# Will this change to a Trainium2 kernel pass its check?

The kernel runs 4 model parts in a row (eva02, gmlpl, whispd, pythia410) on the 8 cores of one Trainium2 chip. It is written with Tile and Bass and kept as a source tree under src/, which a build step joins into one file. The check builds it, runs it in the instruction-level simulator with the race detector on, and compares the outputs with a reference. The source before the change passes.

## The change

~~~diff
--- a/src/pythia410/cache.py
+++ b/src/pythia410/cache.py
@@ -22,8 +22,8 @@
             done.append(s.dve(nc.vector.tensor_copy(dst, ps)))
     s.keep(done, p.kt, *env.arena.homes(banks))
     return done
-def clear(env, p):
-    env.nc.gpsimd.memset(p.qd[:], 0.0)
+def clear(env, s, p):
+    s.keep(s.dve(env.nc.vector.memset(p.qd[:], 0.0)), p.qd)
 def tables(env, p):
     nc, n = env.nc, c.ROT
     both = [c.B, 2, 2, n]
--- a/src/schedule.py
+++ b/src/schedule.py
@@ -115,31 +115,31 @@
         m.gather(w.mix[:], STATS)
     down.rest(env.fill)
     enter = Enter(env, g, k, gb)
-    with meet(env, "a", gb.rows[0][:], w.pays[:]) as m:
+    with meet(env, "a", gb.rows[0][:], w.pays[:], eb.land[:, 2:3, :]) as m:
         norm = OwnNorm(env, gb)
         eva.finish(env, k, e, "b", 2, norm)
         whisp.cross_enter(env, k, w, lambda s: norm.apply(s, eb.out, None))
         m.gather(gb.xn[0][:], SPREAD, a=16)
         whisp.cross_attend(env, k, w)
         m.scatter(w.pay[:], "R (S a) n -> S a R n", a=wc.OWN)
+        m.scatter(eb.part[:, 2:3, :], a=16)
     wload.output_weights(env, w, stream, "co", after=w.mixt)
     pload.keys(env, q, stream, pcache.CHUNKS[3:])
     pload.down(env, q, stream, 1)
     pload.attention_weights(env, q, stream, after=w.pays)
-    with meet(env, "a", w.xn[:], gb.st_all[:], eb.land[:, 2:3, :]) as m:
+    with meet(env, "a", w.xn[:], gb.st_all[:]) as m:
         whisp.join(env, k, w, enter)
         m.gather(w.xn2[:], whisp.TO_ALL)
         m.gather(gb.st_rows[:], STATS)
-        m.scatter(eb.part[:, 2:3, :], a=16)
     pload.up(env, q, stream, after=w.xn)
     pload.values(env, q, stream, 1)
     pload.bias_rows(env, q, stream)
     gmlp.store(env, ga)
     eva.columns(env, k, q.cols)
-    pythia.turn_keys(env, k, q, pcache.CHUNKS[:3], warmers=3)
-    pcache.clear(env, q)
+    pythia.turn_keys(env, k, q, pcache.CHUNKS[:3])
+    eva.finish_rest(env, k, e, 1)
     with meet(env, "a", w.land[:, 0, :], w.y[:]) as m:
-        whisp.feed_forward(env, k, w)
+        whisp.feed_forward(env, k, w, lambda s: pcache.clear(env, s, q))
         m.scatter(w.pd[:], whisp.TO_OWNERS, a=wc.OWN)
         whisp.seed_finish(env, k, w)
         gmlp.norm_gate(env, k, g, "b")
@@ -147,7 +147,6 @@
         whisp.finish(env, k, w)
         m.gather(w.y2own[:], whisp.TO_ALL)
     pload.values(env, q, stream, 0, after=w.y)
-    eva.finish_rest(env, k, e, 1)
     pcache.tables(env, q)
     GmlpPieces(env, g, k, gb).output(env.fill)
     eva.pieces(env, 3)
--- a/src/whispd/steps.py
+++ b/src/whispd/steps.py
@@ -67,10 +67,10 @@
         other.out(s, 5, other.stats(s))
         s.keep(t, p.xn2)
         s.keep(low, a.pairs[0])
-def feed_forward(env, k, p, idle=0):
+def feed_forward(env, k, p, beside):
     with Section(env, "whisp_ffn") as s:
-        warm(env, s, k, idle)
         ready = turn(env, s, p, k, p.xn, p.ht, (4, 6), "g_m", "b_m", None)
+        beside(s)
         warm(env, s, k, 3)
         s.keep(s.now("pe"), p.xn)
         prime(env, s, k, Act.Gelu_apprx_tanh)
~~~

## Review

The change moves eva's scatter of eb.part into the earlier meet, moves eva.finish_rest ahead of the whisp feed-forward meet, and turns pcache.clear into a DVE step beside it. What is the unchanged order in lines 60 to 139 of src/schedule.py?

~~~text
$ cat -n src/schedule.py | sed -n '60,139p'
60	    wload.attention_weights(env, w, stream)
61	    with meet(env, "b", eb.land[:]) as m:
62	        eva.attend(env, pipe)
63	        m.scatter(eb.part[:], a=16)
64	    with meet(env, "a", ea.st_all[:]) as m:
65	        eva.gate_and_sums(env, k, e, 2)
66	        m.gather(ea.st_rows[:], STATS)
67	    eva.low(env, e, "a")
68	    with meet(env, "b", eb.rows[0][:]) as m:
69	        eva.own_norm(env, k, e, "b", 2)
70	        m.gather(eb.xn[0][:], SPREAD, a=16)
71	    eva.pieces(env, 3, (7, 6, 0))
72	    gload.wout(env, g, stream, after=eb.rows[0])
73	    with meet(env, "a", ea.land[:]) as m:
74	        eva.down(env, k, e, "a")
75	        m.scatter(ea.part[:], a=16)
76	    eva.gate_and_seeds(env, k, e, 1)
77	    with meet(env, "a", *[r[:] for r in ga.rows], env.y0[0:2]) as m:
78	        eva.finish(env, k, e, "a", 1, OwnNorm(env, ga))
79	        for part in ga.xn:
80	            m.gather(part[:], SPREAD, a=16)
81	        m.gather(ea.out[:], TO_DRAM, a=16)
82	    last = LastSlot(env, e, k, eb, 0)
83	    with meet(env, "b", eb.st_all[:]) as m:
84	        eva.gate(env, k, e, "b", [1], (0, 2))
85	        eva.gate_last(env, last)
86	        gmlp.ahead(env, k, g)
87	        eva.finish_last(env, last)
88	        m.gather(eb.st_rows[:], STATS)
89	    with meet(env, "a", ga.st_all[:]) as m:
90	        gmlp.project_in(env, k, g, "a", main=False)
91	        m.gather(ga.st_rows[:], STATS)
92	    wenter.residual_rows(env, w)
93	    eva.store(env, ea)
94	    wload.ffn_weights(env, w, stream)
95	    wload.output_weights(env, w, stream, "o", after=ga.st_all)
96	    pload.down(env, q, stream, 0)
97	    gmlp.project_main(env, k, g, "a")
98	    eva.collect_hidden(env, k, e, "b")
99	    down = EvaPieces(env, e, k, eb)
100	    down.down(env.fill)
101	    with meet(env, "a", w.land[:, 0, :], ga.land[:], w.xb[:], env.y1[0:2], eb.land[:, 0:2, :], w.mg[:]) as m:
102	        gmlp.mix(env, k, g, lambda s: normalize(env, s, eb, None))
103	        m.scatter(g.part3[:], whisp.TO_OWNERS, a=wc.OWN)
104	        gmlp.partials(env, k, g)
105	        m.scatter(ga.part[:], a=16)
106	        whisp.enter_rows(env, k, w, g.bout, 1)
107	        m.gather(w.y1[:], whisp.TO_ALL)
108	        eva.pieces(env, 2, (7, 5))
109	        gmlp.finish(env, k, g, "a", ea.out, 1)
110	        m.gather(ga.out[:], TO_DRAM, a=16)
111	        pload.keys(env, q, stream, pcache.CHUNKS[:3], after=w.xb)
112	        whisp.self_norm(env, k, w)
113	        m.scatter(eb.part[:, 0:2, :], a=16)
114	        whisp.self_attend(env, k, w)
115	        m.gather(w.mix[:], STATS)
116	    down.rest(env.fill)
117	    enter = Enter(env, g, k, gb)
118	    with meet(env, "a", gb.rows[0][:], w.pays[:]) as m:
119	        norm = OwnNorm(env, gb)
120	        eva.finish(env, k, e, "b", 2, norm)
121	        whisp.cross_enter(env, k, w, lambda s: norm.apply(s, eb.out, None))
122	        m.gather(gb.xn[0][:], SPREAD, a=16)
123	        whisp.cross_attend(env, k, w)
124	        m.scatter(w.pay[:], "R (S a) n -> S a R n", a=wc.OWN)
125	    wload.output_weights(env, w, stream, "co", after=w.mixt)
126	    pload.keys(env, q, stream, pcache.CHUNKS[3:])
127	    pload.down(env, q, stream, 1)
128	    pload.attention_weights(env, q, stream, after=w.pays)
129	    with meet(env, "a", w.xn[:], gb.st_all[:], eb.land[:, 2:3, :]) as m:
130	        whisp.join(env, k, w, enter)
131	        m.gather(w.xn2[:], whisp.TO_ALL)
132	        m.gather(gb.st_rows[:], STATS)
133	        m.scatter(eb.part[:, 2:3, :], a=16)
134	    pload.up(env, q, stream, after=w.xn)
135	    pload.values(env, q, stream, 1)
136	    pload.bias_rows(env, q, stream)
137	    gmlp.store(env, ga)
138	    eva.columns(env, k, q.cols)
139	    pythia.turn_keys(env, k, q, pcache.CHUNKS[:3], warmers=3)
~~~

Lines 60 to 139 of src/schedule.py show the unchanged order, with down.rest at 116 ahead of both meets. Hazards: eb.part slot 2 unwritten, meet's collective order, finish_rest's banks, the ordering around p.qd. What do the whisp steps around feed_forward touch, in src/whispd/steps.py?

~~~text
$ cat -n src/whispd/steps.py | sed -n '28,107p'
28	def cross_enter(env, k, p, beside):
29	    with Section(env, "whisp_cross_in") as s:
30	        seed_rows(env, s, Halves(env.arena, 0, c.T, 384), [(k.ones[:, :c.T], p.brow[0]), (k.ident[:c.T, :c.T], p.xb)])
31	        warm(env, s, k, 3)
32	        s.keep(self_attention.turn_mix(env, s, p, k, 5), p.mixt)
33	        s.keep(s.now("pe"), p.brow[0], p.xb, k.ones, env.arena.pairs[0])
34	        beside(s)
35	def cross_attend(env, k, p):
36	    a = env.arena
37	    with Section(env, "whisp_cross") as s:
38	        ps = Halves(a, 0, c.T, 384)
39	        ticks = back(env, s, ps, p.mixt, p.wo, None)
40	        s.keep(ticks[-1], p.mixt, p.wo)
41	        t = norm_sum(env, s, p.ln[1], ps, ticks, p.hi, p.xn)
42	        env.fill.put(s, 2, (7, 5))
43	        ready = turn(env, s, p, k, p.xn, p.ht, (4, 6), "g_c", "b_c", t)
44	        low = low_part(env, s, ps, p.hi, p.lo)
45	        s.keep(ready, p.xn)
46	        prime(env, s, k, Act.Exp)
47	        qs, = heads_t(env, s, p, p.ht, ready, (p.q, p.wcq, (2, 3), "b_cq", 0.125, None))
48	        s.keep(s.now("pe"), p.wcq, p.ht)
49	        cross_attention.attend(env, s, p, k, [qs, low, ready])
50	def join(env, k, p, other):
51	    a = env.arena
52	    with Section(env, "whisp_join") as s:
53	        prime(env, s, k, Act.Exp)
54	        env.fill.put(s, 2, (7, 6))
55	        ps = Halves(a, 0, c.OWN, 384)
56	        mine = k.own[c.OWN][:]
57	        seed_rows(env, s, ps, [(k.ones[:, :c.OWN], p.brow[1]), (mine, p.hi), (mine, p.lo)])
58	        def beside():
59	            prime(env, s, k, Act.Gelu_apprx_tanh)
60	            env.fill.put(s, 2, (7, 6))
61	        u = cross_attention.weigh(env, s, p, 4, cross_attention.join(env, s, p, k, beside))
62	        ticks = back(env, s, ps, p.cmixt, p.wco, u)
63	        s.keep(ticks[-1], p.cmixt, p.wco, p.brow[1], p.hi, p.lo, k.own[c.OWN], k.ones)
64	        t = norm_sum(env, s, p.ln[2], ps, ticks, p.oh, p.xn2)
65	        env.fill.put(s, len(env.fill.left), (6, 7))
66	        low = low_part(env, s, ps, p.oh, p.ol)
67	        other.out(s, 5, other.stats(s))
68	        s.keep(t, p.xn2)
69	        s.keep(low, a.pairs[0])
70	def feed_forward(env, k, p, idle=0):
71	    with Section(env, "whisp_ffn") as s:
72	        warm(env, s, k, idle)
73	        ready = turn(env, s, p, k, p.xn, p.ht, (4, 6), "g_m", "b_m", None)
74	        warm(env, s, k, 3)
75	        s.keep(s.now("pe"), p.xn)
76	        prime(env, s, k, Act.Gelu_apprx_tanh)
77	        hid = ffn.up(env, s, p, (0, 1, 2), ready)
78	        warm(env, s, k, 2)
79	        ffn.down_partial(env, s, p, 2, hid, ready)
80	        s.keep(hid, env.arena.pairs[0], env.arena.pairs[1])
81	def seed_finish(env, k, p):
82	    with Section(env, "whisp_seed") as s:
83	        eye = k.ident[:c.OWN, :c.OWN]
84	        t = seed_rows(env, s, Halves(env.arena, 0, c.OWN, 384), [(k.ones[:, :c.OWN], p.brow[2]), (eye, p.oh), (eye, p.ol)])
85	        s.keep(t, p.oh, p.ol, p.brow[2], k.ident, k.ones, env.arena.pairs[0])
86	def finish(env, k, p):
87	    with Section(env, "whisp_out") as s:
88	        ps = Halves(env.arena, 0, c.OWN, 384)
89	        ticks = add_rows(env, s, k, ps, p.land, 1, c.OWN)
90	        s.keep(ticks[-1], p.land, k.picks[c.OWN][0])
91	        copy_halves(env, s, ps, ticks, p.y2own)
92	def store(env, p):
93	    env.nc.sync.dma_start(out=env.outs[2][:, :], in_=p.y[:])
~~~

The lines show fill pieces issued inside whisp_cross (2, line 42) and whisp_join (2, 2, then the rest, lines 54, 60, 65), so eb.part slot 2 may be written after the moved scatter. For EvaPieces (schedule.py 99), how many pieces does rest add in src/eva02/pieces.py, and who writes part slots?

~~~text
$ cat -n src/eva02/pieces.py | sed -n '1,45p'
1	from concourse.mybir import ActivationFunctionType as Act
2	from src.common.section import wait
3	from src.eva02 import config as c
4	class Pieces:
5	    def __init__(self, env, p, k, w):
6	        self.env, self.nc, self.p, self.k, self.w = env, env.nc, p, k, w
7	    def down(self, fill):
8	        for j in range(c.FFK):
9	            fill.add(lambda s, bank, j=j: self.turn_hidden(s, bank, j))
10	        for i in range(self.w.n - 1):
11	            for h in range(2):
12	                fill.add(lambda s, bank, i=i, h=h: self.down_half(s, bank, i, h), needs=i + h == 0)
13	    def rest(self, fill):
14	        for h in range(2):
15	            fill.add(lambda s, bank, h=h: self.down_half(s, bank, self.w.n - 1, h))
16	    def turn_hidden(self, s, bank, j):
17	        nc, p, w = self.nc, self.p, self.w
18	        ps = self.env.arena.bank16(bank, w.n * 128, c.FFW)
19	        for i in range(w.n):
20	            tr = nc.tensor.transpose(ps[:, i * 128:(i + 1) * 128], w.hid[:, i, j * c.FFW:(j + 1) * c.FFW], self.k.ident[:])
21	        t = s.pe(tr)
22	        yield
23	        wait(nc.scalar, t)
24	        u = s.act(nc.scalar.activation(out=w.hidt[:, j, :], in_=ps, func=Act.Identity, scale=p.cols2("g_hid", j), bias=p.cols2("b_hid", j)))
25	        s.keep(t, w.hid, self.k.ident)
26	        s.keep(u, w.hidt, p.cols2.cols)
27	        return u
28	    def down_half(self, s, bank, i, h):
29	        nc, p, w, cols = self.nc, self.p, self.w, slice(h * 512, (h + 1) * 512)
30	        ps = self.env.arena.bank(bank)
31	        for j in range(c.FFK):
32	            mm = nc.tensor.matmul(ps, lhsT=w.hidt[:, j, i * 128:(i + 1) * 128], rhs=p.wdown[:, j, cols], start=j == 0, stop=j == c.FFK - 1)
33	        t = s.pe(mm)
34	        yield
35	        wait(nc.scalar, t)
36	        u = s.act(nc.scalar.copy(w.part[:, i, cols], ps))
37	        s.keep(t, w.hidt, p.wdown)
38	        s.keep(u, w.part)
39	        return u
~~~

src/eva02/pieces.py lines 13 to 15 queue the last tile's two halves into Fill, and line 36 writes w.part with the scalar engine when the piece runs. Enter is built after them. How does Meeting in src/common/exchange.py pair destinations with semaphores?

~~~text
$ cat -n src/common/exchange.py | sed -n '1,60p'
1	from contextlib import contextmanager
2	from src.common.env import GROUPS
3	SCATTER = "R (S a) b n -> S (R a) b n"
4	SPREAD = "R (b a) n -> S (R a) b n"
5	STATS = "R p f -> S p R f"
6	class Meeting:
7	    def __init__(self, cc, dsts):
8	        self.cc, self.left = cc, list(zip(dsts, cc.sems))
9	    def send(self, src, **word):
10	        dst, sem = self.left.pop(0)
11	        inc = self.cc.remote_dma_broadcast_einops(dst, src, remote_sem=sem, **word)
12	        self.cc.wait_inc(sem, inc, acquire=[dst])
13	    def gather(self, src, pattern, **sizes):
14	        self.send(src, repeat=pattern, sizes=sizes or None)
15	    def scatter(self, src, pattern=SCATTER, **sizes):
16	        self.send(src, rearrange=pattern, sizes=sizes)
17	@contextmanager
18	def meet(env, stream, *dsts):
19	    with env.tc.collective(replica_groups=GROUPS, shared_outs=list(dsts), sems=len(dsts), stream=stream) as cc:
20	        yield Meeting(cc, dsts)
~~~

exchange.py lines 6 to 12 pop destinations in call order, so gather to gb.rows, scatter to w.pays and scatter to eb.land match the new lists. Where does src/eva02/plan.py put part and land of wave b?

~~~text
$ cat -n src/eva02/plan.py | sed -n '1,80p'
1	from src.common.arena import F32
2	from src.common.columns import Columns
3	from src.common.norm import NormBuffers, STATS
4	from src.eva02 import config as c
5	class Plan:
6	    def __init__(self, env, k):
7	        a, s = env.arena, env.src
8	        t = a["front"].take
9	        self.x = [t(f"e_x{i}", [128, c.D]) for i in range(c.SLOTS)]
10	        self.xn = [t(f"e_xn{i}", [128, c.D]) for i in range(c.SLOTS)]
11	        self.ht = t("e_ht", [128, c.KT, c.TOKENS])
12	        self.wk, self.wq, self.wv = (t(f"e_w{n}", [128, c.KT, c.COLS]) for n in "kqv")
13	        self.cs = t("e_cs", [128, 2, c.SLOTS, 32])
14	        self.csx = t("e_csx", [128, 2, c.SLOTS, 128])
15	        self.ga16 = t("e_ga16", [128, 2, c.KT])
16	        self.ga = t("e_ga", [128, 2, c.KT], F32)
17	        self.raw = t("e_rawk", [128, c.TOKENS])
18	        self.ln1 = [NormBuffers(a["front"], f"e_ln1_{i}", 128, c.D, k.power) for i in range(c.SLOTS)]
19	        self.turnsin = [t("e_turnsin0", [128, c.TOKENS])]
20	        a["front"].rewind()
21	        self.wgu = t("e_wgu", [128, c.KT, 2, c.FF])
22	        self.wdown = t("e_wdown", [c.FFW, c.FFK, c.D])
23	        t = a["main"].take
24	        self.brow = [None, t("e_brow1", [1, c.D])]
25	        self.bgu = t("e_bgu", [1, 2, c.FF])
26	        self.silu = [t(f"e_silu{i}", [128, c.FF]) for i in range(2)]
27	        vec = [(n, s("eva02_" + n), 128) for n in ("g_m", "b_m")] + [(n, s("eva02_" + n), c.FFW) for n in ("g_hid", "b_hid")]
28	        self.cols2 = Columns(env, a["main"], "e2", 6, vec)
29	        env.main_free = a["main"].at
30	        self.brow[0] = t("e_brow0", [1, c.D])
31	        self.cos = t("e_cos", [128, c.TOKENS])
32	        self.sin = t("e_sin", [128, c.TOKENS])
33	        self.rot = t("e_rot", [128, 128])
34	        self.turnsin.append(t("e_turnsin1", [128, 384]))
35	        self.bq8 = t("e_bq8", [128, 1], F32)
36	        self.kk = t("e_kk", [128, c.TOKENS])
37	        self.v = t("e_v", [128, c.SLOTS, c.COLS])
38	        self.neg = [t(f"e_neg{i}", [128, 1], F32) for i in range(2)]
39	        self.sum = [t(f"e_sum{i}", [128, 1], F32) for i in range(2)]
40	        self.p = [t(f"e_p{i}", [128, c.TOKENS]) for i in range(2)]
41	        self.pt = [t(f"e_pt{i}", [128, c.TOKENS]) for i in range(2)]
42	        self.wo = t("e_wo", [128, c.D])
43	        self.w = {w: Wave(env, a["wave_" + w], k, w) for w in c.WAVES}
44	        self.cols = Columns(env, a["main"], "e", 6, [(n, s("eva02_" + n), 128) for n in ("b_q", "b_k", "b_v")])
45	class Wave:
46	    def __init__(self, env, zone, k, w):
47	        t, n, own = zone.take, len(c.WAVES[w]), c.own_rows(w)
48	        self.name, self.slots, self.own, self.n = w, c.WAVES[w], own, n
49	        self.land = t(f"e_land_{w}", [128, n, c.D])
50	        parts, width = range(c.PARTS[w]), c.D // c.PARTS[w]
51	        self.rows = [t(f"e_rows{i}_{w}", [128, n, width]) for i in parts]
52	        self.ht = t(f"e_ht2_{w}", [128, c.KT, n * 128])
53	        self.part = t(f"e_part_{w}", [128, n, c.D])
54	        self.raw = t(f"e_raw_{w}", [128, n * 128])
55	        self.q = t(f"e_q_{w}", [128, n * 128])
56	        self.mixt = t(f"e_mixt_{w}", [128, n * 128])
57	        self.xo = t(f"e_xo_{w}", [own, c.D])
58	        self.x1 = t(f"e_x1_{w}", [own, c.D], F32)
59	        self.xn = [t(f"e_xn2{i}_{w}", [own, width]) for i in parts]
60	        self.ln = NormBuffers(zone, f"e_ln2_{w}", own, c.D, k.power)
61	        self.hid = t(f"e_hid_{w}", [128, n, c.FF])
62	        self.hst = t(f"e_hst_{w}", [128, n, STATS], F32)
63	        self.st_rows = t(f"e_str_{w}", [n * STATS, 128], F32)
64	        self.st_all = t(f"e_sta_{w}", [n * STATS, 8, 128], F32)
65	        self.mv = t(f"e_mv_{w}", [128, n, 2], F32)
66	        self.hidt = t(f"e_hidt_{w}", [c.FFW, c.FFK, n * 128])
67	        self.out = env.arena["link"].take(f"e_out_{w}", [own, c.D])
~~~

eva02/plan.py lines 49 to 67 place land first in the wave zone, then rows, ht2, part; eb is in wave_b. Which gb tiles overlie eb.land or eb.part in src/gmlpl/plan.py?

~~~text
$ cat -n src/gmlpl/plan.py | sed -n '1,70p'
1	from concourse import bass
2	from src.common.arena import F32
3	from src.common.columns import Columns
4	from src.common.norm import NormBuffers, STATS
5	from src.gmlpl import config as c
6	class Plan:
7	    def __init__(self, env, k):
8	        a, s = env.arena, env.src
9	        t = a["front"].take
10	        env.gmlp_weights = a["front"].at
11	        self.win = t("g_win", [128, c.KT, 2, c.CH])
12	        self.wout = t("g_wout", [128, c.CK, c.D])
13	        at = a["front"].at
14	        self.wpos = t("g_wpos", [128, c.TILES, c.TOKENS])
15	        env.gmlp_positions = at, a["front"].at
16	        self.wt = t("g_wt", [128, c.TILES, c.TOKENS])
17	        self.gs = t("g_gs", [128, c.CH])
18	        self.bs = t("g_bs", [128, c.CH])
19	        self.v = [t(f"g_v{i}", [128, c.CH]) for i in range(c.TILES)]
20	        t = a["link"].take
21	        self.bv = t("g_bv", [1, c.CH])
22	        self.bpos = t("g_bpos", [1, c.TOKENS])
23	        self.bout = t("g_bout", [1, c.D])
24	        me = env.rank_on(env.nc.sync)
25	        vec = [(n, s("gmlpl_" + n + "0"), 128) for n in ("g_a", "b_a")]
26	        vec += [("b_u", env.ins["gmlpl_b_in0"][bass.ds(me * c.CH, c.CH)], 128)]
27	        self.cols = Columns(env, a["link"], "g", 6, vec)
28	        for w in c.WAVES:
29	            a["wave_" + w].rewind()
30	        self.w = {w: Wave(env, a["wave_" + w], k, w) for w in c.WAVES}
31	        self.part3 = a["wave_a"].take("g_part3", [96, c.D])
32	class Wave:
33	    def __init__(self, env, zone, k, w):
34	        t, n = zone.take, len(c.WAVES[w])
35	        self.name, self.tiles, self.n = w, c.WAVES[w], n
36	        self.tokens = slice(self.tiles[0] * 128, self.tiles[-1] * 128 + 128)
37	        self.part = t(f"g_part_{w}", [128, n, c.D])
38	        parts, width = range(c.PARTS[w]), c.D // c.PARTS[w]
39	        self.xn = [t(f"g_xn{i}_{w}", [c.OWN, width]) for i in parts]
40	        self.out = t(f"g_out_{w}", [c.OWN, c.D])
41	        self.ln = NormBuffers(zone, f"g_ln_{w}", c.OWN, c.D, k.power)
42	        self.rows = [t(f"g_rows{i}_{w}", [128, n, width]) for i in parts]
43	        self.ht = t(f"g_ht_{w}", [128, c.KT, n * 128])
44	        self.land = t(f"g_land_{w}", [128, n, c.D])
45	        self.u = t(f"g_u_{w}", [128, c.CK, n * 128])
46	        self.vst = t(f"g_vst_{w}", [128, n, STATS], F32)
47	        self.st_rows = t(f"g_str_{w}", [n * STATS, 128], F32)
48	        self.st_all = t(f"g_sta_{w}", [n * STATS, 8, 128], F32)
49	        self.mv = t(f"g_mv_{w}", [128, n, 2], F32)
~~~

gmlpl/plan.py lines 37 to 42 place part, then xn, in the rewound wave_b, so gb.xn[0] may overlie eb.land slot 2, where the moved scatter lands, in the same meet in which cross_enter writes gb.xn[0]. What widths, wave tuples, PARTS and take rule fix both offsets?

~~~text
$ grep -rnE '^(D|WAVES|PARTS|OWN|TILES|SLOTS|FFK|KT|FF|FFW|CH|CK|TOKENS|[A-Z, ]+) = |def own_rows|def take|def rewind|self\.at\b|def homes|def bank' src
src/gmlpl/config.py:2:D = 768
src/gmlpl/config.py:3:KT = D // 128
src/gmlpl/config.py:4:CH = 384
src/gmlpl/config.py:5:CK = CH // 128
src/gmlpl/config.py:6:INNER = 3072
src/gmlpl/config.py:7:TILES = 4
src/gmlpl/config.py:8:TOKENS = 128 * TILES
src/gmlpl/config.py:9:EPS = 1e-5
src/gmlpl/config.py:10:WAVES = {"a": (0, 1), "b": (2, 3)}
src/gmlpl/config.py:11:OWN = 32
src/gmlpl/config.py:12:PARTS = {"a": 2, "b": 1}
src/gmlpl/config.py:13:SHARDS = {"gmlpl_g_s0": (ALL8,), "gmlpl_b_s0": (ALL8,), "gmlpl_w_out0": (ALL8, None)}
src/gmlpl/output.py:22:def own_rows(env, s, p, k, w, x, pair):
src/schedule.py:33:ZONES = (("const", 1792), ("front", 43520), ("main", 22528), ("wave_a", 33920), ("wave_b", 44288), ("side", 58496), ("link", 8192))
src/schedule.py:34:ORDERED = {mybir.EngineType.PE, mybir.EngineType.Activation, mybir.EngineType.DVE, mybir.EngineType.Pool}
src/common/norm.py:4:STATS = 6
src/common/warm.py:2:BANK = 7
src/common/arena.py:3:WIDTH = {BF16: 2, F32: 4, U8: 1}
src/common/arena.py:4:BASE = 16512
src/common/arena.py:5:TOP = 229312
src/common/arena.py:6:HOME = (0, 0, 1, 1, 2, 2, 3, 4)
src/common/arena.py:9:        self.nc, self.name, self.start, self.end, self.at, self.high = nc, name, start, end, start, start
src/common/arena.py:10:    def take(self, name, shape, dtype=BF16):
src/common/arena.py:15:        assert self.at + size <= self.end, f"zone {self.name}: {name} needs {size} bytes, {self.end - self.at} left"
src/common/arena.py:16:        tensor = self.nc.alloc_sbuf_tensor_at(name, list(shape), dtype, offset=self.at)
src/common/arena.py:17:        self.at += size
src/common/arena.py:18:        self.high = max(self.high, self.at)
src/common/arena.py:20:    def rewind(self, to=None):
src/common/arena.py:21:        self.at = self.start if to is None else to
src/common/arena.py:35:    def homes(self, banks):
src/common/arena.py:37:    def bank(self, i, n=512, rows=128):
src/common/arena.py:39:    def bank16(self, i, n=1024, rows=128):
src/common/stream.py:1:RING = 12
src/common/env.py:4:CORES = 8
src/common/env.py:5:GROUPS = [list(range(CORES))]
src/common/env.py:6:AX = mybir.AxisListType
src/common/exchange.py:3:SCATTER = "R (S a) b n -> S (R a) b n"
src/common/exchange.py:4:SPREAD = "R (b a) n -> S (R a) b n"
src/common/exchange.py:5:STATS = "R p f -> S p R f"
src/whispd/config.py:3:D = 768
(97 lines in all)
~~~

The list gives gmlp D 768, OWN 32, wave b of 2 tiles and 1 part, and take advances by size (arena.py 10 to 18), but the eva lines were cut. What are D, SLOTS, WAVES, PARTS, FFK and own_rows in src/eva02/config.py?

~~~text
$ cat -n src/eva02/config.py | sed -n '1,40p'
1	ORDER = (1, 2, 3, 4, 0)
2	SLOTS = len(ORDER)
3	TOKENS = 128 * SLOTS
4	D = 1024
5	KT = D // 128
6	HEADS = 2
7	HD = 64
8	COLS = HEADS * HD
9	FF = 336
10	FFK, FFW = 3, 112
11	EPS = 1e-6
12	PARTS = {"a": 2, "b": 1}
13	WAVES = {"a": (0, 1), "b": (2, 3, 4)}
14	ALL8 = ("core_a", "core_b", "hbm")
15	SHARDS = {
16	    "eva02_w_q": (None, ALL8), "eva02_w_k": (None, ALL8), "eva02_w_v": (None, ALL8),
17	    "eva02_b_q": (ALL8,), "eva02_b_k": (ALL8,), "eva02_b_v": (ALL8,),
18	    "eva02_w_o": (ALL8, None),
19	    "eva02_w_gate": (None, ALL8), "eva02_w_up": (None, ALL8), "eva02_b_gate": (ALL8,), "eva02_b_up": (ALL8,),
20	    "eva02_g_hid": (ALL8,), "eva02_b_hid": (ALL8,), "eva02_w_down": (ALL8, None),
21	}
22	def own_rows(wave):
23	    return 16 * len(WAVES[wave])
~~~

Config gives eva D 1024: eb.land slot 2 is bytes 4096 to 6144 of wave_b, and gb.xn[0] is 3072 to 4608 (2 x 768 x 2, then 768 x 2), so 4096 to 4608 are shared. Which lines of lib/concourse/tile.py hold the collective's entry, shared_outs and wait_inc rules?

~~~text
$ grep -rnE 'shared_outs|acquire=|def collective|def wait_inc|def remote_dma_broadcast|ready_to_receive|synchronizes' lib/concourse/tile.py
(library or docs, not printed)
~~~

That grep pointed to lib/concourse/tile.py, the class text near 615 to 690, wait_inc at 727 and the builder from 2266 on. Where does src/gmlpl/enter.py's OwnNorm write gb.xn[0]?

~~~text
$ cat -n src/gmlpl/enter.py | sed -n '1,50p'
1	from src.common.norm import row_apply_parts, row_stats
2	from src.gmlpl import config as c
3	class OwnNorm:
4	    def __init__(self, env, w):
5	        self.env, self.w = env, w
6	    def stats(self, s, sums, ticks, home):
7	        sums = [(sums[0][:c.OWN], ticks[0]), (sums[1][:c.OWN, :c.D - 512], ticks[1])]
8	        self.section, self.ready = s, row_stats(self.env, s, self.w.ln, sums, c.EPS)
9	        s.keep(self.w.ln.read, home)
10	        return self.w.ln.read
11	    def apply(self, s, x, ready):
12	        ready = [self.ready, ready] if s is self.section else None
13	        s.keep(row_apply_parts(self.env, s, self.w.ln, self.w.xn, x[:c.OWN], ready), x)
~~~

enter.py line 13 writes gb.xn through row_apply_parts inside whisp_cross_in, after the new meet has opened. Does src/whispd/steps.py 8 to 27 drain Fill ahead of down.rest, so that whisp_cross takes the two rest pieces?

~~~text
$ cat -n src/whispd/steps.py | sed -n '8,27p'
8	from src.whispd.block import back, heads_t, low_part, norm_sum, turn
9	TO_OWNERS = "R (S a) n -> S (R a) n"
10	TO_ALL = "R a n -> S (R a) n"
11	def enter_rows(env, k, p, bias, pair, idle=0):
12	    with Section(env, "whisp_enter") as s:
13	        warm(env, s, k, idle)
14	        enter.own_rows(env, s, p, k, bias, pair)
15	def self_norm(env, k, p):
16	    with Section(env, "whisp_norm") as s:
17	        t = row_norm(env, s, [p.ln[0]], [(p.xb[:], p.xn[:], None)], c.EPS)
18	        s.keep(t, p.xb, p.xn)
19	        env.fill.put(s, len(env.fill.left), (7, 5))
20	def self_attend(env, k, p):
21	    with Section(env, "whisp_self") as s:
22	        ready = turn(env, s, p, k, p.xn, p.ht, (4, 6), "g_a", "b_a", None)
23	        warm(env, s, k, 2)
24	        s.keep(ready, p.xn)
25	        prime(env, s, k, Act.Exp)
26	        got = self_attention.project(env, s, p, k, ready)
27	        self_attention.attend(env, s, p, k, *got)
~~~

steps.py line 19 drains Fill in self_norm, before down.rest queues the last halves at schedule.py 116, so line 42 takes both halves ahead of the moved scatter. For the overlap, what do lines 2414 to 2493 of lib/concourse/tile.py, in the builder, do with the shared APs at the ready signal?

~~~text
$ cat -n lib/concourse/tile.py | sed -n '2414,2493p'
(library or docs, not printed)
~~~

Lines 2480 to 2492 of tile.py put the shared APs in the release list of the first, high-priority ready signal, except where the groups are HBM pairs, which the group of 8 here is not; the lines read there hold no refusal of a later local write. The open items are finish_rest's body, the ordering around p.qd, and the detector's exact report. Does the check report the race on the 512 shared bytes of wave_b?

## Verdict

1. The change moves the eb.part slot 2 scatter into the meet of schedule.py 118, moves finish_rest ahead of feed-forward, and makes clear a DVE memset.
2. Source ready: self_norm drains Fill (whispd/steps.py 19), rest then queues two halves (schedule.py 116, pieces.py 13-15), and whisp_cross takes two (line 42) before the scatter. Closed.
3. Pairing: exchange.py 10 pops destinations in order; both new lists match. Closed.
4. Bytes of wave_b: e_land_b comes first, 1024 x 2 bytes per slot, so slot 2 is 4096 to 6144. gmlpl/plan.py 29 rewinds; g_part_b is 2 x 768 x 2 = 3072, so gb.xn[0] is 3072 to 4608. Shared: 4096 to 4608.
5. Before, the slot was released by the next meet (schedule.py 129), opened after the gather of gb.xn[0]. Now the ready signal releases it at 118 (tile.py 2482-2487), before cross_enter writes gb.xn[0] (enter.py 13) and the gather reads it. A faster peer may then scatter into these bytes; wait_inc acquires the slot only afterwards, and no line read makes a peer's scatter wait for this core's gather. This weighs most: a data race.
6. Tile's ordering of p.qd's memset was not read. Open, likely harmless. The body of finish_rest and its pair 1 are open, likely harmless.

Forecast: data race.

## The check

~~~text
tile_stack_eva02_gmlpl_whispd_pythia410.py: 50 modules, 2734 lines
E   concourse.bass_interp.WorkerRaceCondition: Worker process crashed during simulation: 1 (exit code 1), 3 (exit code 1), 4 (exit code 1), 5 (exit code 1), 7 (exit code 1), 8 (exit code 1)
E   Worker 1 raised bass_rust.RaceCondition: Multi-core race on timed_kernel/e_land_b_192: prior op issued by core 0, current op issued by core 1 (detected on core 0)
E   WRITE(timed_kernel/e_land_b_192) without proper synchronization with prior op READ(timed_kernel/g_xn0_b_246) that updates DMAHOSTGEN1_88 to 128, but this WRITE only waited on DMAHOSTGEN1_88 >= 112. The prior op reads the source of core 0's remote-DMA group 29: 8 of 8 directions arrived; core 0 semaphore 119: arrival value 46, this WRITE is ordered after 32; core 2 semaphore 119: arrival value 46, this WRITE is ordered after 32; core 4 semaphore 119: arrival value 46, this WRITE is ordered after 32; core 3 semaphore 119: arrival value 46, this WRITE is ordered after 32; core 1 semaphore 119: arrival value 46, this WRITE is ordered after 48; core 6 semaphore 119: arrival value 46, this WRITE is ordered after 32; core 7 semaphore 119: arrival value 46, this WRITE is ordered after 32; core 5 semaphore 119: arrival value 46, this WRITE is ordered after 32 (semaphore values counted in increments since the start of the program).
E   Prior Instruction I-2459 :  PL RemoteDMABroadcastHostgenTriggerAnt wait:S[monotonic_255]>=R[Pool_monotonic_255_cnt] out=[dt.bfloat16@timed_kernel/g_rows0_b_250_set:[[1536, 128], [1, 1536]]] in=[dt.bfloat16@timed_kernel/g_xn0_b_246_set:[[768, 32], [1, 768]]] contiguous_bytes=1536 remote_sem=119 remote_sem_name=collective_2_88 local_sem_update=SyncUpdate(sync_type='semaphore', id=128, ant_name='DMAHOSTGEN1_88', update_mode='sem-add-imm', update_value=16, update_reg=None) src_stride_d=0 src_stride_i=4194304 src_stride_j=262144 dst_stride_s=4194304 dst_stride_i=1536 dst_stride_j=262144 dim_i=2 dim_j=16 dst_shared=False cce=0 cce_dtype=0 replica_group_size=8 port_peer_only=False  layer=timed_kernel
E   Current Instruction I-2635 :  PL RemoteDMABroadcastHostgenTriggerAnt wait:S[DMAHOSTGEN1_88]>=128 out=[dt.bfloat16@timed_kernel/e_land_b_192_set+2048:[[3072, 128], [1, 1024]]] in=[dt.bfloat16@timed_kernel/e_part_b_195_set+2048:[[3072, 128], [1, 1024]]] contiguous_bytes=2048 remote_sem=121 remote_sem_name=collective_4_88 local_sem_update=SyncUpdate(sync_type='semaphore', id=130, ant_name='DMAHOSTGEN3_88', update_mode='sem-add-imm', update_value=16, update_reg=None) src_stride_d=4194304 src_stride_i=262144 src_stride_j=0 dst_stride_s=4194304 dst_stride_i=262144 dst_stride_j=0 dim_i=16 dim_j=1 dst_shared=False cce=0 cce_dtype=0 replica_group_size=8 port_peer_only=False  layer=timed_kernel
E   Prior READ AP: PhysicalAccessPattern(ap=[[768, 16], [12288, 2], [1, 768]], offset=0, dtype=dt.bfloat16, dynamic_ap_info=None, memref='timed_kernel/g_xn0_b_246', memsetref='timed_kernel/g_xn0_b_246_set', shape_register=None, bass_ap=None)
E   Current WRITE AP: PhysicalAccessPattern(ap=[[3072, 16], [1, 1024]], offset=51200, dtype=dt.bfloat16, dynamic_ap_info=None, memref='timed_kernel/e_land_b_192', memsetref='timed_kernel/e_land_b_192_set', shape_register=None, bass_ap=None)
E   Shadow view of prior READ:1525
E   Shadow view of current WRITE:1725
E   Prior Instruction Traceback:
E     File "test_sim_stack_eva02_gmlpl_whispd_pythia410.py", line 1161, in test_tile_stack_eva02_gmlpl_whispd_pythia410
E       _rtest()
E     File "test_sim_stack_eva02_gmlpl_whispd_pythia410.py", line 867, in test_tile_stack_eva02_gmlpl_whispd_pythia410
E       _ret = tile_stack_eva02_gmlpl_whispd_pythia410_kernel(tc, ins, outs)
E     File "src/main.py:9, in tile_stack_eva02_gmlpl_whispd_pythia410_kernel
E       schedule__run(tc, ins, outs)
E     File "src/schedule.py:179, in schedule__run
E       schedule__program(env, k, stream, e, g, w, q)
E     File "src/schedule.py:122, in schedule__program
E       m.gather(gb.xn[0][:], common_exchange__SPREAD, a=16)
E     File "src/common/exchange.py:14, in gather
E       self.send(src, repeat=pattern, sizes=sizes or None)
E     File "src/common/exchange.py:11, in send
E       inc = self.cc.remote_dma_broadcast_einops(dst, src, remote_sem=sem, **word)
E     File "concourse/tile.py", line 989, in remote_dma_broadcast_einops
E     File "concourse/bass.py", line 830, in remote_dma_broadcast_einops
E   Current Instruction Traceback:
E     File "test_sim_stack_eva02_gmlpl_whispd_pythia410.py", line 1161, in test_tile_stack_eva02_gmlpl_whispd_pythia410
E       _rtest()
E     File "test_sim_stack_eva02_gmlpl_whispd_pythia410.py", line 867, in test_tile_stack_eva02_gmlpl_whispd_pythia410
E       _ret = tile_stack_eva02_gmlpl_whispd_pythia410_kernel(tc, ins, outs)
E     File "src/main.py:9, in tile_stack_eva02_gmlpl_whispd_pythia410_kernel
E       schedule__run(tc, ins, outs)
E     File "src/schedule.py:179, in schedule__run
E       schedule__program(env, k, stream, e, g, w, q)
E     File "src/schedule.py:125, in schedule__program
E       m.scatter(eb.part[:, 2:3, :], a=16)
E     File "src/common/exchange.py:16, in scatter
...
E       trigger = self.tc.nc.gpsimd.remote_dma_broadcast_einops(
E     File "concourse/bass.py", line 830, in remote_dma_broadcast_einops
E   (The other workers' errors are in this exception's `raised`, and on stderr.)
1 failed
~~~

## Finding the cause

The report gave a data race as weighed: core 1's scatter into e_land_b is unordered with core 0's gather reading g_xn0_b. A cure may swap g_part and g_xn in gmlpl/plan.py. Who touches xn, part, out and land of the gmlp wave in src/gmlpl?

~~~text
$ grep -rnE '\b(w|p|self\.w|gb|ga)\.(xn|part|out|land|part3)\b' src/gmlpl
src/gmlpl/output.py:24:    ticks = sum_rows(env, s, k, ps, w.land, w.n, 16, [(k.ones[:, :c.OWN], p.bout), (k.ident[:c.OWN, :c.OWN], x[:c.OWN, :c.D])])
src/gmlpl/output.py:25:    s.keep(ticks[-1], w.land, p.bout, k.picks[16][0], k.ident, k.ones, x)
src/gmlpl/output.py:26:    return lambda: copy_halves(env, s, ps, ticks, w.out)
src/gmlpl/steps.py:52:        t = output.partial(env, s, p, w, slice(1, 192, 2), 96, 0, p.part3, mixed)
src/gmlpl/steps.py:53:        s.keep(t, p.part3)
src/gmlpl/steps.py:58:            t = output.partial(env, s, p, w, slice(i * 128, (i + 1) * 128), 128, (2, 0)[i], w.part[:, i, :], [None] * c.CK)
src/gmlpl/steps.py:59:            s.keep(t, w.part)
src/gmlpl/enter.py:13:        s.keep(row_apply_parts(self.env, s, self.w.ln, self.w.xn, x[:c.OWN], ready), x)
src/gmlpl/pieces.py:95:        u = s.act(nc.scalar.copy(w.part[:, i, cols], ps))
src/gmlpl/pieces.py:97:        s.keep(u, w.part)
~~~

Grep shows g_part of wave b is filled from pieces.py 95, and g_xn is written from enter.py 13. Which lines of src/eva02/own.py define sum_ffn and rest, and where do they keep land?

~~~text
$ grep -rnE 'def |land|keep|wait|out' src/eva02/own.py
5:from src.common.section import wait
7:def high(x):
9:def seed_attention(env, s, p, k, w, pair):
11:    s.keep(t, w.xo, p.brow[0], k.ident, k.ones)
12:def sum_attention(env, s, k, w, pair):
13:    ticks = add_rows(env, s, k, Halves(env.arena, pair, w.own, 512), w.land, w.n, 16)
14:    s.keep(ticks[-1], w.land, k.picks[16][0])
16:def norm_attention(env, s, k, w, pair, ticks, pipe=None):
23:        wait(nc.scalar, w.ln.read[h])
30:    s.keep(copied, env.arena.pairs[pair])
31:    s.keep(done, w.x1)
32:def low(env, s, w):
33:    t = s.pool(env.nc.gpsimd.tensor_tensor(out=w.xo[:], in0=w.x1[:], in1=high(w.x1), op=Alu.subtract))
34:    s.keep(t, w.x1, w.xo)
35:def seed_ffn(env, s, p, k, w, pair, whole):
39:    s.keep(t, p.brow[1], k.ones, env.arena.pairs[pair])
41:        s.keep(t, w.x1, w.xo, k.ident)
42:def sum_ffn(env, s, k, w, pair):
44:    ticks = add_rows(env, s, k, ps, w.land, 2, 16)
45:    s.keep(ticks[-1], w.land, k.picks[16][0])
47:def add_residual(env, s, w, ps, ticks, rows=slice(0, 32)):
49:        wait(env.nc.vector, ticks[h])
50:        t = s.dve(env.nc.vector.tensor_tensor(out=w.out[rows, ps.cols(h)], in0=ps[h], in1=w.x1[rows, ps.cols(h)], op=Alu.add))
51:    s.keep(t, w.out, w.x1, ps.home)
53:def rest(env, s, p, k, w, pair):
56:    ticks = add_rows(env, s, k, ps, w.land[:, 2:3, :], 1, 16)
57:    s.keep(ticks[-1], w.land, k.picks[16][0], p.brow[1], k.ones)
59:def copy_out(env, s, w, ps, ready, pair):
61:        wait(env.nc.scalar, ready[h])
62:        copied = s.act(env.nc.scalar.copy(w.out[:, ps.cols(h)], ps[h]))
63:    s.keep(copied, w.out, env.arena.pairs[pair])
~~~

own.py line 44 sums land slots 0 and 1 for finish, line 56 reads slot 2 in rest, and lines 45 and 57 keep land. With g_xn moved to the front of its zone, do row_stats and row_apply_parts wait for both halves, so wave a cannot overwrite e_land slot 0 early?

~~~text
$ cat -n src/common/norm.py | sed -n '1,80p'
1	from concourse.mybir import AluOpType as Alu
2	from src.common.arena import F32
3	from src.common.section import wait
4	STATS = 6
5	def chunks(n, most=512):
6	    parts = -(-n // most)
7	    while n % parts:
8	        parts += 1
9	    return parts, n // parts
10	class NormBuffers:
11	    def __init__(self, zone, name, rows, n, power):
12	        self.power = power
13	        parts, _ = chunks(n)
14	        self.rows = rows
15	        self.st = zone.take(f"{name}_st", [rows, parts, STATS], F32)
16	        self.mv = zone.take(f"{name}_mv", [rows, 2], F32)
17	def power(env, s, x, eps, power, ready, busy=False):
18	    nc = env.nc
19	    engine, mark = (nc.gpsimd, s.pool) if busy else (nc.vector, s.dve)
20	    wait(engine, ready)
21	    wait(nc.gpsimd, mark(engine.tensor_scalar(out=x, in0=x, scalar1=eps, scalar2=None, op0=Alu.add)))
22	    return s.pool(nc.gpsimd.tensor_tensor(out=x, in0=x, in1=power, op=Alu.pow))
23	def row_stats(env, s, buf, src, eps, ready=None, busy=False):
24	    nc = env.nc
25	    if not isinstance(src, list):
26	        parts, width = chunks(src.shape[-1])
27	        src = [(src[:, i * width:(i + 1) * width], ready) for i in range(parts)]
28	    buf.read = []
29	    for i, (piece, tick) in enumerate(src):
30	        wait(nc.vector, tick)
31	        t = s.dve(nc.vector.bn_stats(out=buf.st[:, i, :], in_=piece))
32	        buf.read.append(t)
33	    wait(nc.vector, t)
34	    t = buf.aggregated = s.dve(nc.vector.bn_aggr(out=buf.mv[:], in_=buf.st[:]))
35	    t = power(env, s, buf.mv[:, 1:2], eps, buf.power[:buf.rows, :], t, busy)
36	    s.keep(t, buf.st, buf.mv, buf.power)
37	    return t
38	def row_apply(env, s, buf, out, src, ready, free=None):
39	    nc = env.nc
40	    wait(nc.vector, ready, free)
41	    t = s.dve(nc.vector.tensor_scalar(out=out, in0=src, scalar1=buf.mv[:, 0:1], scalar2=buf.mv[:, 1:2], op0=Alu.subtract, op1=Alu.mult))
42	    s.keep(t, buf.mv)
43	    return t
44	def row_apply_parts(env, s, buf, outs, src, ready):
45	    wait(env.nc.vector, ready)
46	    at = 0
47	    for out in outs:
48	        n = out.shape[-1]
49	        t = s.dve(env.nc.vector.tensor_scalar(out=out[:], in0=src[:, at:at + n], scalar1=buf.mv[:, 0:1], scalar2=buf.mv[:, 1:2], op0=Alu.subtract, op1=Alu.mult))
50	        s.keep(t, out)
51	        at += n
52	    s.keep(t, buf.mv)
53	    return t
54	def row_norm(env, s, bufs, jobs, eps):
55	    stats, out = [], []
56	    for i, (src, _, ready) in enumerate(jobs):
57	        stats.append(row_stats(env, s, bufs[i], src, eps, ready))
58	        if i:
59	            out.append(row_apply(env, s, bufs[i - 1], jobs[i - 1][1], jobs[i - 1][0], stats[i - 1]))
60	    out.append(row_apply(env, s, bufs[len(jobs) - 1], jobs[-1][1], jobs[-1][0], stats[-1]))
61	    return out
~~~

norm.py lines 30 to 35 and 45 make the write of wave a's g_xn wait for statistics over both summed halves, so a new place over e_land slot 0 is safe there; wave b's finish is a section before cross_enter. Does the kernel pass when g_xn precedes g_part in each gmlp wave, with the moved scatter kept?

The message names a multi-core race: core 1's write to e_land_b from schedule.py 125 against core 0's gather reading g_xn0_b, from line 122. e_land_b slot 2 fills bytes 4096 to 6144 of wave_b (2 x 1024 x 2 onward), and g_xn0_b fills 3072 to 4608, behind g_part_b's 2 x 768 x 2; 512 bytes are shared. The change listed eb.land[:, 2:3, :] in the meet at line 118, so the ready signal lends the slot before cross_enter writes g_xn0_b and before the gather reads it. Core 1's scatter waits for DMAHOSTGEN1_88 >= 128, and the message also shows it ordered after 48 on core 1's own semaphore 119, past the arrival value 46; on core 0's semaphore 119, and on those of the six other cores, it is ordered after 32, short of 46. Before the change, the slot was lent by the next meet.

~~~diff
--- a/src/gmlpl/plan.py
+++ b/src/gmlpl/plan.py
@@ -34,9 +34,9 @@
         t, n = zone.take, len(c.WAVES[w])
         self.name, self.tiles, self.n = w, c.WAVES[w], n
         self.tokens = slice(self.tiles[0] * 128, self.tiles[-1] * 128 + 128)
-        self.part = t(f"g_part_{w}", [128, n, c.D])
         parts, width = range(c.PARTS[w]), c.D // c.PARTS[w]
         self.xn = [t(f"g_xn{i}_{w}", [c.OWN, width]) for i in parts]
+        self.part = t(f"g_part_{w}", [128, n, c.D])
         self.out = t(f"g_out_{w}", [c.OWN, c.D])
         self.ln = NormBuffers(zone, f"g_ln_{w}", c.OWN, c.D, k.power)
         self.rows = [t(f"g_rows{i}_{w}", [128, n, width]) for i in parts]
~~~

Likely passes: g_xn0_b moves to bytes 0 to 1536, over e_land_b slot 0, which eva.finish has summed by then; g_part_b moves to 1536 to 4608 and is filled after finish_rest has read slot 2. The open risk is the ordering around p.qd, which the first race may have hidden.

~~~text
tile_stack_eva02_gmlpl_whispd_pythia410.py: 50 modules, 2734 lines
Relative error of output 0 in the simulator: 5.331e-03
Relative error of output 1 in the simulator: 6.434e-03
Relative error of output 2 in the simulator: 7.831e-03
Relative error of output 3 in the simulator: 8.292e-03
1 passed
~~~

The fix was run again with one part left out at a time (lines of the changed kernel):
- src/gmlpl/plan.py:37: needed; without it: E   concourse.bass_interp.WorkerRaceCondition: Worker process crashed during simulation: 1 (exit code 1), 2 (exit code 1), 3 (exit code 1), 4 (exit code 1), 5 (exit code 1), 6 (exit code 1), 7 (exit c
- src/gmlpl/plan.py:40: needed; without it: E   AttributeError: 'gmlpl_plan__Wave' object has no attribute 'part'

## Why

In src/gmlpl/plan.py g_xn0_b followed g_part_b, filling bytes 3072 to 4608 of wave_b; e_land_b slot 2 fills 4096 to 6144. The change listed that slot in the meet at src/schedule.py 118, whose gather reads g_xn0_b, and scattered into it there. The run reports a RaceCondition: core 1's scatter into e_land_b against core 0's gather read of g_xn0_b; on core 0's semaphore 119 the write was ordered after 32, short of the arrival value 46. With g_xn placed ahead of g_part and the moved scatter kept, the kernel passed.

Lending slot 2 of e_land_b in the meet that gathers g_xn0_b failed while the two shared bytes; lending it in the following meet held, and so did lending it in the gather's meet with g_xn0_b off that slot's bytes.

Read before the verdict: src/schedule.py:60-139, src/whispd/steps.py:28-107, src/eva02/pieces.py:1-45, src/common/exchange.py:1-60, src/eva02/plan.py:1-80, src/gmlpl/plan.py:1-70, src/eva02/config.py:1-40, src/gmlpl/enter.py:1-50, src/whispd/steps.py:8-27, lib/concourse/tile.py:2414-2493.
